# Will this change to a Trainium2 kernel pass its check?

The kernel runs 3 model parts in a row (fnetb, mingru, cerebras) on the 8 cores of one Trainium2 chip. It is written with Tile and Bass and kept as a source tree under src/, which a build step joins into one file. The check builds it, runs it in the instruction-level simulator with the race detector on, and compares the outputs with a reference. The source before the change passes.

## The change

~~~diff
--- a/src/cerebras/dense.py
+++ b/src/cerebras/dense.py
@@ -29,7 +29,7 @@
 def down(core):
     c, mem, out = core, core.mem, core.bank[0][:, 0:192]
     w = c.stream.use(*(f"cd{k}" for k in range(6)))
-    wait(c.PE, *c.late.now)
+    wait(c.PE, *c.last.now)
     c.PE.matmul(out, lhsT=mem["ones"][:], rhs=mem["end_bias"][:], start=True, stop=False)
     for n, (first, last) in enumerate(PARTS):
         wait(c.PE, *c.links.hidden[n].now)
--- a/src/cerebras/heads.py
+++ b/src/cerebras/heads.py
@@ -32,7 +32,7 @@
 def value(core):
     c, mem, out = core, core.mem, ring.take(core, 4)[0:64, 0:384]
     w = c.stream.use(*(f"cv{k}" for k in range(3)))
-    wait(c.PE, *c.late.now)
+    wait(c.PE, *c.last.now)
     c.PE.matmul(out, lhsT=mem["ones"][:, 0:64], rhs=mem["v_bias"][:], start=True, stop=False)
     for k in range(12):
         ins = c.PE.matmul(out, lhsT=mem["h_t"][:, k, :], rhs=w[k // 4][:, k % 4, :], start=False, stop=k == 11)
--- a/src/common/core.py
+++ b/src/common/core.py
@@ -9,16 +9,16 @@
         nc = tc.nc
         self.PE, self.ACT, self.DVE, self.POOL, self.SP = nc.tensor, nc.scalar, nc.vector, nc.gpsimd, nc.sync
         self.pe, self.act, self.dve, self.pool = (Tick(tc, n) for n in ("pe", "act", "dve", "pool"))
-        self.first, self.early, self.small, self.late = (Tick(tc, n) for n in ("first", "early", "small", "late"))
+        self.first, self.early, self.small, self.last = (Tick(tc, n) for n in ("first", "early", "small", "last"))
         self.table = [Tick(tc, f"table{i}") for i in range(7)]
         self.mem = Arena(nc)
         self.bank = self.mem.banks
         self.columns = Columns(self)
         self.stream = Stream(self)
         self.links = Links(self)
-        self.listed = [self.pe, self.act, self.dve, self.pool, self.first, self.early, self.small, self.late]
+        self.listed = [self.pe, self.act, self.dve, self.pool, self.first, self.early, self.small, self.last]
         self.listed += self.table + self.stream.ticks
-        self.together = [self.first, self.early, self.small, self.late, *self.table]
+        self.together = [self.first, self.early, self.small, self.last, *self.table]
         self.free = {}
         self.marks = {}
         self.evacuated = [[] for _ in range(8)]
--- /dev/null
+++ b/src/common/held.py
@@ -0,0 +1,15 @@
+def held(eng, value, most):
+    reg = eng.alloc_register()
+    eng.reg_mov(reg, value)
+    return eng.snap(reg, donate=True).with_bounds(min_val=0, max_val=most)
+class Places:
+    def __init__(self, eng, rank):
+        half = rank % 2
+        self.first = {n: held(eng, half * n, n) for n in (6, 12)}
+        self.second = {n: held(eng, (1 - half) * n, n) for n in (6, 12)}
+        self.entering = held(eng, half * 24 + rank // 2, 27)
+class Late:
+    def __init__(self, eng, rank):
+        late = (rank + 6) // 8
+        self.count, self.column = held(eng, late * 16, 16), held(eng, late * 128, 128)
+
--- a/src/mingru/carry.py
+++ b/src/mingru/carry.py
@@ -2,9 +2,8 @@
 from src.common.tick import wait
 A = mybir.AluOpType
 def in_order(core, tile, width):
-    half = core.rank % 2
-    flat = tile[:].rearrange("p s c -> p (s c)")
-    return flat[:, bass.ds(half * width, width)], flat[:, bass.ds((1 - half) * width, width)]
+    flat, places = tile[:].rearrange("p s c -> p (s c)"), core.places
+    return flat[:, bass.ds(places.first[width], width)], flat[:, bass.ds(places.second[width], width)]
 def join(core, v):
     c, V, step = core, core.DVE, core.mem["step"]
     first, second = in_order(c, c.mem["last"], 12)
@@ -24,20 +23,20 @@
     c.DVE.memset(mem["joined"][:], 0.0)
     c.cleared = c.dve.by(c.DVE.memset(mem["steps_t"][:, 0, :], 0.0))
     wait(c.POOL, c.dve, v)
-    c.links.gather(c.links.ends, mem["steps_t"][:, 1, :], mem["step_t"][:], pattern="R p f -> S (R p) f")
+    c.links.gather(c.links.ends, mem["steps_t"][:, 1, :], mem["step_t"][:], False, "R p f -> S (R p) f")
     c.holds(c.pe, *c.names("step", "ident32"), bank)
     c.holds(c.dve, mem["step_t"])
     c.holds(c.pool, mem["step_t"])
 def receive(core):
     c, mem, bank = core, core.mem, core.bank[0]
-    late = (c.rank + 6) // 8
-    wait(c.DVE, c.dve, c.cleared)
-    c.DVE.wait_ge(c.links.ends.sem, late * 16)
-    steps = mem["steps_t"][:].rearrange("p s f -> p (s f)")[:, bass.ds(late * 128, 128)]
-    wait(c.PE, c.dve, c.dve.by(c.DVE.tensor_copy(mem["picked"][:], steps)))
+    wait(c.POOL, c.dve, c.cleared)
+    c.POOL.wait_ge(c.links.ends.sem, c.late.count)
+    steps = mem["steps_t"][:].rearrange("p s f -> p (s f)")[:, bass.ds(c.late.column, 128)]
+    wait(c.PE, c.pool, c.pool.by(c.POOL.tensor_copy(mem["picked"][:], steps)))
     v = c.pe.by(c.PE.transpose(bank[:, 0:96], mem["picked"][:], mem["ident32"][0:96, 0:96]))
     c.holds(c.pe, mem["picked"], mem["ident32"], bank)
-    c.holds(c.dve, mem["steps_t"], mem["picked"])
+    c.holds(c.pool, mem["steps_t"], mem["picked"])
+    c.holds(c.dve, mem["steps_t"])
     return v
 def combine(core, received):
     c, V, out, joined = core, core.DVE, core.mem["carries"], core.mem["joined"]
@@ -49,7 +48,7 @@
     wait(V, c.dve, v)
     v = c.dve.by(V.tensor_tensor_scan(out[:], joined[:, 1, :], joined[:, 0, :], 0.0, op0=A.mult, op1=A.add))
     wait(V, c.dve, v)
-    entering = out[:, bass.ds(c.rank % 2 * 24 + c.rank // 2, 6, step=4)]
+    entering = out[:, bass.ds(c.places.entering, 6, step=4)]
     first, second = in_order(c, c.mem["carry"], 6)
     ends, _ = in_order(c, c.mem["last"], 12)
     V.tensor_copy(first, entering)
--- a/src/mingru/out.py
+++ b/src/mingru/out.py
@@ -8,7 +8,7 @@
     if s == 0:
         terms.append((mem["ident"][:], lambda h: mem["keep"][:, 384 * h : 384 * h + 384], None))
         if bias:
-            terms.append((mem["ones"][:], lambda h: mem[bias][:, 384 * h : 384 * h + 384], c.late.now))
+            terms.append((mem["ones"][:], lambda h: mem[bias][:, 384 * h : 384 * h + 384], c.last.now))
     counts = sums.product(c, s, terms)
     c.holds(c.pe, mem["hidden"])
     if s == 0:
--- a/src/mingru/trail.py
+++ b/src/mingru/trail.py
@@ -1,22 +1,27 @@
 from concourse import mybir
 from src.common.tick import wait
 A = mybir.AluOpType
+POOLED = 4
 def prepare(core, sided):
-    c, mem, V = core, core.mem, core.DVE
-    wait(V, c.act, sided)
-    for f in range(6):
-        for name in ("product", "state"):
-            t = mem[name][:, f, :]
-            v = c.dve.by(V.tensor_tensor(t, t, mem["side"][:, f, :], op=A.mult))
-    c.holds(c.dve, *c.names("product", "state", "side"))
-    return v
+    c, mem, counts = core, core.mem, []
+    for eng, tick, chunks in ((c.DVE, c.dve, range(POOLED)), (c.POOL, c.pool, range(POOLED, 6))):
+        wait(eng, c.act, sided)
+        for f in chunks:
+            for name in ("product", "state"):
+                t = mem[name][:, f, :]
+                ins = eng.tensor_tensor(t, t, mem["side"][:, f, :], op=A.mult)
+        counts.append(tick.by(ins))
+        c.holds(tick, *c.names("product", "state", "side"))
+    return counts
 def trail(core, carried, prepared):
     c, mem, V = core, core.mem, core.DVE
-    wait(V, c.dve, max(carried, prepared))
+    wait(V, c.dve, max(carried, prepared[0]))
     counts = {}
     for s in (1, 0):
         at = slice(128 * s, 128 * s + 128)
         for f in range(6):
+            if f == POOLED:
+                wait(V, c.pool, prepared[1])
             ins = V.scalar_tensor_tensor(mem["hidden"][:, f, at], mem["product"][:, f, at], mem["carry"][:, s, f : f + 1], mem["state"][:, f, at], op0=A.mult, op1=A.add)
             counts[s, f] = c.dve.by(ins)
     c.holds(c.dve, *c.names("product", "state", "carry", "hidden"))
--- a/src/plan.py
+++ b/src/plan.py
@@ -19,7 +19,7 @@
     first = (("gain_row", "fnetb_g_b0"), ("bias_row", "fnetb_b_b0"), ("down_bias", "fnetb_b_m0down"))
     last = (("out_bias", "mingru_b_o"), ("v_bias", "cerebras_b_v"), ("o_bias", "cerebras_b_o"), ("end_bias", "cerebras_b_down"))
     early_rows = core.columns.loads(0) + [lambda v=v: consts.put(core, core.early, *v) for v in first]
-    small = core.columns.loads(1) + [lambda v=v: consts.put(core, core.late, *v) for v in last]
+    small = core.columns.loads(1) + [lambda v=v: consts.put(core, core.last, *v) for v in last]
     tables, up, down, gates, sides = fnetb.tables(ins), fnetb.up(ins), fnetb.down(ins), mingru.gates(ins), mingru.sides(ins)
     gated, gated_down, heads, dense = mingru.up(ins), mingru.down(ins), cerebras.heads(ins), cerebras.dense(ins)
     first, y, o = [*up, *down, *keys(0, 2), *gates[:1]], sides[:3], sides[3:]
--- a/src/schedule.py
+++ b/src/schedule.py
@@ -6,6 +6,7 @@
 from src.common.arena import BF
 from src.common.core import Core
 from src.common.flip import flip
+from src.common.held import Late, Places
 from src.common.ready import preload, spare, warm
 from src.common.tick import wait, waits
 from src.fnetb import angles, columns, config as fnetb, down, finish, tables, tokens, up
@@ -17,7 +18,7 @@
     plan.stream(c)
     c.turned, c.keys, c.pairs, c.scanned = [], Keys(c), 0, [0, 0]
     c.parts = [[c.nc.dram_tensor(f"gather{i}{n}", [256, 768], BF) for n in range(4)] for i in (0, 1)]
-    c.last = c.nc.dram_tensor("gather2", [128, 1536], BF)
+    c.third = c.nc.dram_tensor("gather2", [128, 1536], BF)
     with c.section("all layers"):
         fnet_layer(c)
         gates_part(c)
@@ -25,7 +26,7 @@
         attention(c, hand_over(c))
         dense_part(c)
     stores = [(outs[i][256 * n : 256 * n + 256, :], part[:, :]) for i, parts in enumerate(c.parts) for n, part in enumerate(parts)]
-    for some in (stores[:1], stores[1:7], stores[7:], [(outs[2][:, :], c.last[:, :])]):
+    for some in (stores[:1], stores[1:7], stores[7:], [(outs[2][:, :], c.third[:, :])]):
         store(c, some)
 def store(c, pairs):
     for arm in c.tc.SwitchCoreId([mybir.EngineType.SP], n=128):
@@ -41,7 +42,8 @@
     tables.load(c)
     c.stream.pump()
     consts.build(c)
-    c.rank = c.DVE.partition_id()
+    c.places = Places(c.DVE, c.DVE.partition_id())
+    c.late = Late(c.POOL, c.POOL.partition_id())
     warm(c, 36)
     c.links.greet(c.table[1].now)
     spare(c)
@@ -103,8 +105,10 @@
     carry.exchange(c, joined)
     c.stream.pump()
     prepared = trail.prepare(c, sided)
-    c.keys.flip("aaaaaaaaaa")
-    counts = trail.trail(c, carry.combine(c, carry.receive(c)), prepared)
+    c.keys.flip("aaaaaa")
+    received = carry.receive(c)
+    c.keys.flip("aaaa")
+    counts = trail.trail(c, carry.combine(c, received), prepared)
     warm(c, 10)
     c.stream.pump()
     product = lambda s: out.product(c, s, "go", 6, lambda f: (c.dve, counts[s, f]), "out_bias")
@@ -177,5 +181,5 @@
     dense.up(c, ready)
     c.holds(c.pool, c.parts[1][3])
     warm(c, 24)
-    last.finish(c, dense.down(c), c.last)
+    last.finish(c, dense.down(c), c.third)
 
~~~

## Review

The change renames core.late to core.last, adds register-held values for rank, and moves part of trail.prepare and carry.receive to POOL. This look asks which lines of src/ use rank, late, last, places or third, so that a name left behind by the renaming would show.

~~~text
$ grep -rnE '\.(rank|late|last|places|third)\b|"(late|last)"|getattr|setattr' src
src/schedule.py:20:    c.last = c.nc.dram_tensor("gather2", [128, 1536], BF)
src/schedule.py:28:    for some in (stores[:1], stores[1:7], stores[7:], [(outs[2][:, :], c.last[:, :])]):
src/schedule.py:44:    c.rank = c.DVE.partition_id()
src/schedule.py:180:    last.finish(c, dense.down(c), c.last)
src/common/core.py:12:        self.first, self.early, self.small, self.late = (Tick(tc, n) for n in ("first", "early", "small", "late"))
src/common/core.py:19:        self.listed = [self.pe, self.act, self.dve, self.pool, self.first, self.early, self.small, self.late]
src/common/core.py:21:        self.together = [self.first, self.early, self.small, self.late, *self.table]
src/common/stream.py:41:        return lambda: setattr(self, "depth", depth)
src/plan.py:22:    small = core.columns.loads(1) + [lambda v=v: consts.put(core, core.late, *v) for v in last]
src/mingru/plan.py:7:    "last": ("values", LATER + 22528, (128, 2, 12), F32),
src/mingru/scan.py:15:    V.tensor_copy(mem["last"][:, :, 6:12], at_end("product"))
src/mingru/scan.py:16:    v = c.dve.by(V.tensor_copy(mem["last"][:, :, 0:6], at_end("state")))
src/mingru/scan.py:17:    c.holds(c.dve, *c.names("product", "state", "last"))
src/mingru/out.py:11:            terms.append((mem["ones"][:], lambda h: mem[bias][:, 384 * h : 384 * h + 384], c.late.now))
src/mingru/carry.py:5:    half = core.rank % 2
src/mingru/carry.py:10:    first, second = in_order(c, c.mem["last"], 12)
src/mingru/carry.py:16:    c.holds(c.dve, step, c.mem["last"])
src/mingru/carry.py:33:    late = (c.rank + 6) // 8
src/mingru/carry.py:52:    entering = out[:, bass.ds(c.rank % 2 * 24 + c.rank // 2, 6, step=4)]
src/mingru/carry.py:54:    ends, _ = in_order(c, c.mem["last"], 12)
src/mingru/carry.py:59:    c.holds(c.dve, out, joined, *c.names("carry", "last"), c.bank[0])
src/cerebras/dense.py:32:    wait(c.PE, *c.late.now)
src/cerebras/heads.py:35:    wait(c.PE, *c.late.now)
src/build.py:6:module's names by string (globals(), getattr on a module), assignments to another module's names.
src/build.py:52:            if ours and (n not in self.tree.body or getattr(n, "level", 0)):
src/build.py:85:        at = f"{path_of(self.name)}:{getattr(n, 'lineno', 0)}"
src/build.py:116:            outer = [*a.defaults, *filter(None, a.kw_defaults), *getattr(n, "decorator_list", ())]
src/build.py:117:            outer += [x for x in (*(y.annotation for y in args), getattr(n, "returns", None)) if x]
~~~

The grep listed the late readers in heads, dense, out, plan and core, all of which the change renames. This look asks how the whole of src/mingru/carry.py orders exchange, receive and combine.

~~~text
$ cat -n src/mingru/carry.py | sed -n '1,62p'
1	from concourse import bass, mybir
2	from src.common.tick import wait
3	A = mybir.AluOpType
4	def in_order(core, tile, width):
5	    half = core.rank % 2
6	    flat = tile[:].rearrange("p s c -> p (s c)")
7	    return flat[:, bass.ds(half * width, width)], flat[:, bass.ds((1 - half) * width, width)]
8	def join(core, v):
9	    c, V, step = core, core.DVE, core.mem["step"]
10	    first, second = in_order(c, c.mem["last"], 12)
11	    two = lambda ap: ap.rearrange("p (k f) -> p k f", k=2)
12	    wait(V, c.dve, v)
13	    v = c.dve.by(V.tensor_tensor(two(step[:]), two(first), second[:, 6:12].unsqueeze(1).broadcast_to([128, 2, 6]), op=A.mult))
14	    wait(V, c.dve, v)
15	    v = c.dve.by(V.tensor_tensor(step[:, 0:6], step[:, 0:6], second[:, 0:6], op=A.add))
16	    c.holds(c.dve, step, c.mem["last"])
17	    return v
18	def exchange(core, v):
19	    c, mem, bank = core, core.mem, core.bank[0]
20	    wait(c.PE, c.dve, v)
21	    w = c.pe.by(c.PE.transpose(bank[0:12, 0:128], mem["step"][:], mem["ident32"][:]))
22	    wait(c.DVE, c.pe, w)
23	    v = c.dve.by(c.DVE.tensor_copy(mem["step_t"][:], bank[0:12, 0:128]))
24	    c.DVE.memset(mem["joined"][:], 0.0)
25	    c.cleared = c.dve.by(c.DVE.memset(mem["steps_t"][:, 0, :], 0.0))
26	    wait(c.POOL, c.dve, v)
27	    c.links.gather(c.links.ends, mem["steps_t"][:, 1, :], mem["step_t"][:], pattern="R p f -> S (R p) f")
28	    c.holds(c.pe, *c.names("step", "ident32"), bank)
29	    c.holds(c.dve, mem["step_t"])
30	    c.holds(c.pool, mem["step_t"])
31	def receive(core):
32	    c, mem, bank = core, core.mem, core.bank[0]
33	    late = (c.rank + 6) // 8
34	    wait(c.DVE, c.dve, c.cleared)
35	    c.DVE.wait_ge(c.links.ends.sem, late * 16)
36	    steps = mem["steps_t"][:].rearrange("p s f -> p (s f)")[:, bass.ds(late * 128, 128)]
37	    wait(c.PE, c.dve, c.dve.by(c.DVE.tensor_copy(mem["picked"][:], steps)))
38	    v = c.pe.by(c.PE.transpose(bank[:, 0:96], mem["picked"][:], mem["ident32"][0:96, 0:96]))
39	    c.holds(c.pe, mem["picked"], mem["ident32"], bank)
40	    c.holds(c.dve, mem["steps_t"], mem["picked"])
41	    return v
42	def combine(core, received):
43	    c, V, out, joined = core, core.DVE, core.mem["carries"], core.mem["joined"]
44	    steps = c.bank[0][:, 0:72].rearrange("p (g h k) -> p h k g", g=3, h=2)
45	    wait(V, c.pe, received)
46	    for k in (0, 1):
47	        to = joined[:, k, :].rearrange("p (h f g) -> p h f g", h=2, g=4)[:, :, :, 1:4]
48	        v = c.dve.by(V.tensor_copy(to, steps[:, :, 6 * k : 6 * k + 6]))
49	    wait(V, c.dve, v)
50	    v = c.dve.by(V.tensor_tensor_scan(out[:], joined[:, 1, :], joined[:, 0, :], 0.0, op0=A.mult, op1=A.add))
51	    wait(V, c.dve, v)
52	    entering = out[:, bass.ds(c.rank % 2 * 24 + c.rank // 2, 6, step=4)]
53	    first, second = in_order(c, c.mem["carry"], 6)
54	    ends, _ = in_order(c, c.mem["last"], 12)
55	    V.tensor_copy(first, entering)
56	    v = c.dve.by(V.tensor_tensor(second, entering, ends[:, 6:12], op=A.mult))
57	    wait(V, c.dve, v)
58	    v = c.dve.by(V.tensor_tensor(second, second, ends[:, 0:6], op=A.add))
59	    c.holds(c.dve, out, joined, *c.names("carry", "last"), c.bank[0])
60	    return v
~~~

Carry shows steps_t copied by DVE after a wait on links.ends at 16 for late cores. This look asks which files define the links, the ticks, the gather and the holds, and where partition_id or wait_ge are used in src/.

~~~text
$ grep -rnE '^class |def gather|def holds|def by|def wait|partition_id|wait_ge|c\.POOL\.|def fan_out|def to_root' src
src/schedule.py:44:    c.rank = c.DVE.partition_id()
src/common/arena.py:5:class Arena:
src/common/core.py:6:class Core:
src/common/core.py:29:    def holds(self, tick, *tensors):
src/common/core.py:34:class Section:
src/common/stream.py:17:class Load:
src/common/stream.py:21:class Stream:
src/common/tick.py:1:class Tick:
src/common/tick.py:5:    def by(self, ins, k=1):
src/common/tick.py:15:def wait(eng, tick, value):
src/common/tick.py:17:        eng.wait_ge(tick.sem, value - tick.base)
src/common/tick.py:19:def waits(eng, pairs):
src/common/columns.py:7:class Columns:
src/common/exchange.py:16:class Links:
src/common/exchange.py:32:        for arm in c.POOL.switch_core_id(n=ARMS):
src/common/exchange.py:33:            c.POOL.remote_dma(theirs, mine, arrived.sem, read.sem, **route(arm, arm.logical % 8 ^ 1))
src/common/exchange.py:36:        return c.pool.by(c.POOL.nop())
src/common/exchange.py:37:    def gather(self, arrived, theirs, mine, settle=True, pattern="R p f -> S p R f"):
src/common/exchange.py:47:        for arm in c.POOL.switch_core_id(n=ARMS):
src/common/exchange.py:52:                    c.POOL.wait_ge(self.read.sem, after[rank])
src/common/exchange.py:57:        return c.pool.by(c.POOL.nop())
src/common/exchange.py:62:    def fan_out(self, arrived, theirs, mine, await_=()):
src/common/exchange.py:68:                G.wait_ge(tick.sem, 8)
src/common/exchange.py:72:    def to_root(self, i, theirs, mine):
src/common/exchange.py:75:        return self.arms(send, lambda rank: G.wait_ge(arrived.sem, 96) if rank == 0 else None)
src/common/exchange.py:83:            c.POOL.wait_ge(self.hello.sem, 16)
src/common/exchange.py:85:                c.POOL.nop().then_inc(self.calm.sem, 1)
src/fnetb/tables.py:5:    pids = {c.SP: c.SP.partition_id(), c.ACT: c.ACT.partition_id()}
src/mingru/carry.py:35:    c.DVE.wait_ge(c.links.ends.sem, late * 16)
src/cerebras/plan.py:18:def by_fours(source):
src/cerebras/keys.py:4:class Keys:
src/build.py:43:class Module:
~~~

The grep placed gather in src/common/exchange.py. This look asks what gather with settle False does on POOL there.

~~~text
$ cat -n src/common/exchange.py | sed -n '1,80p'
1	from concourse.libnrt import PhysicalAddress
2	from concourse.replica_groups import get_dma_mask_from_physical, logical_to_physical_core_id
3	from src.common.tick import Tick, wait
4	ARMS = 128
5	def route(arm, rank):
6	    there = PhysicalAddress.from_phys(logical_to_physical_core_id(arm.logical - arm.logical % 8 + rank))
7	    return dict(pid=there.pnc, routing_id=there.rid, dma_engine_mask=get_dma_mask_from_physical(arm.pa.phys, there.phys))
8	def engines(to):
9	    return bin(to["dma_engine_mask"]).count("1")
10	def share_out(arm, rank):
11	    to, narrow = route(arm, rank), min(route(arm, r)["dma_engine_mask"] for r in range(8))
12	    if to["dma_engine_mask"] != narrow:
13	        to["dma_engine_mask"] &= ~narrow
14	    assert engines(to) == 8, to
15	    return to
16	class Links:
17	    def __init__(self, core):
18	        tick = lambda name: Tick(core.tc, name, fresh=True)
19	        self.core = core
20	        self.sent, self.lent, self.cast, self.read = (tick(n) for n in ("sent", "lent", "cast", "read"))
21	        self.pair, self.shared = ([tick(f"{n}{e}") for e in range(4)] for n in ("pair", "shared"))
22	        self.ends, self.mix, self.x = (tick(n) for n in ("ends_in", "mix_in", "x_in"))
23	        self.hidden = [tick(f"hidden_in{n}") for n in range(4)]
24	        self.rows, self.stats, self.slices = (tick(n) for n in ("rows_in", "stats_in", "slices_in"))
25	        self.calm = tick("calm")
26	        self.hello = tick("hello")
27	        self.root = [tick(f"root{i}") for i in range(3)]
28	        self.reads = dict.fromkeys(range(8), 0)
29	        self.waited = dict.fromkeys(range(8), 0)
30	    def to_pair(self, arrived, read, theirs, mine):
31	        c = self.core
32	        for arm in c.POOL.switch_core_id(n=ARMS):
33	            c.POOL.remote_dma(theirs, mine, arrived.sem, read.sem, **route(arm, arm.logical % 8 ^ 1))
34	        arrived.arrives(16)
35	        read.arrives(16)
36	        return c.pool.by(c.POOL.nop())
37	    def gather(self, arrived, theirs, mine, settle=True, pattern="R p f -> S p R f"):
38	        c, G = self.core, self.core.POOL
39	        G.remote_dma_broadcast_einops(theirs, mine, arrived.sem, self.cast.sem, repeat=pattern)
40	        self.cast.arrives(G.remote_dma_broadcast_local_sem_inc)
41	        arrived.arrives(16)
42	        if settle:
43	            wait(G, *self.cast.now)
44	        c.pool.by(G.nop())
45	    def arms(self, send, landed=None):
46	        c, after = self.core, dict(self.reads)
47	        for arm in c.POOL.switch_core_id(n=ARMS):
48	            rank = arm.logical % 8
49	            after[rank] = self.reads[rank] + send(arm, rank)
50	            if landed:
51	                if after[rank] > self.waited[rank]:
52	                    c.POOL.wait_ge(self.read.sem, after[rank])
53	                landed(rank)
54	        self.reads = after
55	        if landed:
56	            self.waited = dict(after)
57	        return c.pool.by(c.POOL.nop())
58	    def transfer(self, arm, rank, arrived, theirs, mine, by=route):
59	        to = by(arm, rank)
60	        self.core.POOL.remote_dma(theirs, mine, arrived.sem, self.read.sem, **to)
61	        return engines(to)
62	    def fan_out(self, arrived, theirs, mine, await_=()):
63	        G, transfer = self.core.POOL, self.transfer
64	        def send(arm, rank):
65	            return sum(transfer(arm, r, arrived, theirs, mine(r), share_out) for r in range(8)) if rank == 0 else 0
66	        def landed(rank):
67	            for tick in await_:
68	                G.wait_ge(tick.sem, 8)
69	        return self.arms(send, landed if await_ else None)
70	    def calm_down(self):
71	        self.arms(lambda arm, rank: 0, lambda rank: self.core.POOL.nop().then_inc(self.calm.sem, 1) if rank else None)
72	    def to_root(self, i, theirs, mine):
73	        G, arrived = self.core.POOL, self.root[i]
74	        send = lambda arm, rank: self.transfer(arm, 0, arrived, theirs(rank), mine)
75	        return self.arms(send, lambda rank: G.wait_ge(arrived.sem, 96) if rank == 0 else None)
76	    def greet(self, after):
77	        c, t = self.core, self.core.mem["hello"]
78	        v = c.dve.by(c.DVE.memset(t[:, 0:8], 0.0))
79	        wait(c.POOL, c.dve, v)
80	        wait(c.POOL, *after)
~~~

Gather with settle False leaves cast unwaited. The first grep placed the tile last of MinGRU in src/mingru/plan.py line 7. This look asks where picked, steps_t, step_t, product, state, side and carry lie in memory.

~~~text
$ cat -n src/mingru/plan.py | sed -n '1,50p'
1	from src.common.arena import BF, F32
2	LATER = 24576
3	TENSORS = {
4	    "state": ("values", LATER, (128, 6, 256), F32), "product": ("values", LATER + 6144, (128, 6, 256), F32),
5	    "decay": ("values", LATER + 12288, (128, 4, 128), F32), "drop": ("values", LATER + 14336, (128, 4, 128), F32),
6	    "feed": ("values", LATER + 16384, (128, 4, 128), F32), "side": ("values", LATER + 18432, (128, 6, 256), BF),
7	    "last": ("values", LATER + 22528, (128, 2, 12), F32),
8	    "step": ("values", LATER + 22624, (128, 12), F32), "carries": ("values", LATER + 23072, (128, 48), F32),
9	    "carry": ("values", LATER + 23328, (128, 2, 6), F32), "joined": ("values", LATER + 23392, (128, 2, 48), F32),
10	    "step_t": ("act", 35680, (12, 128), F32), "steps_t": ("act", 31584, (96, 2, 128), F32), "picked": ("act", 32608, (96, 128), F32), "opened": ("act", 3072, (128, 2, 256), BF),
11	    "forget_bias": ("const", 5376, (128, 12), F32), "out_bias": ("const", 3840, (1, 768), BF),
12	}
13	def pairs(ins, name):
14	    return ins[name].rearrange("(k c p) d -> k p c d", p=128, c=2)
15	def gates(ins):
16	    w = {n: pairs(ins, f"mingru_w_{n}") for n in "fu"}
17	    return [(f"g{n}{k}", w[n][k], (128, 2, 768), 2) for k in range(3) for n in "fu"]
18	def sides(ins):
19	    return [(f"g{n}{k}", pairs(ins, f"mingru_w_{n}")[k], (128, 2, 768), 2) for n in "yo" for k in range(3)]
20	def up(ins):
21	    w = {n: ins[f"mingru_w_m{m}"].rearrange("(k c p) d -> k p c d", p=128, c=3) for n, m in (("mg", "gate"), ("mu", "up"))}
22	    return [(f"{n}{k}", w[n][k], (128, 3, 1024), 4) for k in range(2) for n in ("mg", "mu")]
23	def down(ins):
24	    return [(f"md{k}", pairs(ins, "mingru_w_mdown")[k], (128, 2, 768), 2) for k in range(4)]
~~~

Where the other act and values tiles lie is still unseen. This look asks which tiles of src/ are placed in the act region, to find what shares bytes with picked at 32608, steps_t at 31584 and step_t at 35680.

~~~text
$ grep -rnE '\("act", |\("values", [A-Z0-9]' src
src/common/shared.py:3:    "xt0": ("act", 0, (128, 2, 6, 128), BF), "xt1": ("act", 3072, (128, 2, 6, 128), BF), "hidden": ("act", 6144, (128, 12, 256), BF),
src/common/shared.py:4:    "send": ("act", 12288, (128, 768), BF), "rows": ("act", 13824, (128, 768), BF), "keep": ("act", 15360, (128, 768), BF),
src/common/shared.py:5:    **{f"recv{e}": ("act", 16896 + 1536 * e, (128, 768), BF) for e in range(4)},
src/common/shared.py:6:    "stat": ("act", 39424, (128, 8), F32), "raw": ("act", 39456, (128, 12), F32), "spare": ("act", 39520, (128, 8), F32),
src/common/shared.py:7:    "square_sums": ("act", 39552, (128, 2), F32), "diag": ("act", 13824, (128, 128), BF),
src/fnetb/plan.py:4:    "cos_t": ("values", 0, (128, 2, 1024), BF), "sin_t": ("values", 4096, (128, 2, 1024), BF), "x_cols": ("values", 8192, (128, 8, 384), BF),
src/fnetb/plan.py:5:    "angles": ("values", 14336, (128, 8, 512), BF), "x_rows": ("values", LATER, (128, 768), BF), "mixed": ("values", LATER + 3072, (128, 3, 512), BF),
src/fnetb/plan.py:6:    "gain_rows": ("values", LATER + 6144, (128, 768), BF), "bias_rows": ("values", LATER + 7680, (128, 768), BF),
src/fnetb/plan.py:7:    "wide": ("values", LATER + 9216, (128, 768), F32), "gain_row": ("act", 23040, (1, 768), BF), "bias_row": ("act", 24576, (1, 768), BF),
src/mingru/plan.py:4:    "state": ("values", LATER, (128, 6, 256), F32), "product": ("values", LATER + 6144, (128, 6, 256), F32),
src/mingru/plan.py:5:    "decay": ("values", LATER + 12288, (128, 4, 128), F32), "drop": ("values", LATER + 14336, (128, 4, 128), F32),
src/mingru/plan.py:6:    "feed": ("values", LATER + 16384, (128, 4, 128), F32), "side": ("values", LATER + 18432, (128, 6, 256), BF),
src/mingru/plan.py:7:    "last": ("values", LATER + 22528, (128, 2, 12), F32),
src/mingru/plan.py:8:    "step": ("values", LATER + 22624, (128, 12), F32), "carries": ("values", LATER + 23072, (128, 48), F32),
src/mingru/plan.py:9:    "carry": ("values", LATER + 23328, (128, 2, 6), F32), "joined": ("values", LATER + 23392, (128, 2, 48), F32),
src/mingru/plan.py:10:    "step_t": ("act", 35680, (12, 128), F32), "steps_t": ("act", 31584, (96, 2, 128), F32), "picked": ("act", 32608, (96, 128), F32), "opened": ("act", 3072, (128, 2, 256), BF),
src/cerebras/plan.py:5:    "flipped_keys": ("keys", 0, (128, 192, 128), BF), "values": ("values", 0, (128, 48, 512), BF),
src/cerebras/plan.py:6:    "row_in": ("act", 16896, (64, 768), BF), "rows_in": ("act", 23040, (64, 768), BF), "stat_in": ("act", 39584, (64, 8), F32),
src/cerebras/plan.py:7:    "all_mix": ("act", 26112, (128, 8, 192), BF),
src/cerebras/plan.py:8:    "all_x": ("act", 18432, (128, 8, 102), F32), "x_sent": ("act", 29600, (128, 102), F32), "h_t": ("act", 3072, (128, 12, 64), BF), "q_t": ("act", 4608, (128, 192), BF),
src/cerebras/plan.py:9:    "k_t": ("act", 4992, (128, 192), BF), "qk": ("act", 5376, (128, 192), F32), "new_v": ("act", 36608, (64, 384), BF),
src/cerebras/plan.py:10:    "spread": ("act", 37376, (64, 3, 64), BF), "scores": ("act", 0, (128, 192), F32), "weights": ("act", 768, (64, 384), BF),
src/cerebras/plan.py:11:    "fourfold": ("act", 23040, (64, 3, 4, 128), BF), "weights_t": ("act", 34656, (128, 4, 192), BF), "mix_t": ("act", 36192, (128, 192), BF),
src/cerebras/plan.py:12:    "x_own": ("act", 37760, (128, 192), F32), "end_bias": ("act", 30368, (1, 192), BF),
src/cerebras/plan.py:13:    "x_slice": ("act", 30752, (128, 192), BF), "peak": ("act", 31136, (64, 16), F32), "y_own": ("act", 31200, (128, 192), BF),
src/cerebras/plan.py:14:    "wide_rows": ("act", 31584, (128, 1536), BF), "h2_t": ("act", 0, (128, 12, 128), BF), "hidden3": ("act", 3072, (128, 6, 128), BF),
src/cerebras/plan.py:15:    "all_hidden0": ("act", 6144, (128, 8, 128), BF), "all_hidden1": ("act", 8192, (128, 8, 256), BF),
src/cerebras/plan.py:16:    "all_hidden2": ("act", 12288, (128, 8, 256), BF), "all_hidden3": ("act", 16384, (128, 8, 128), BF),
~~~

The grep gave act tiles and, in src/cerebras/plan.py line 5, a tile named values that covers the bytes of state, product and side. This look asks in src/plan.py what loads go over those bytes.

~~~text
$ cat -n src/plan.py | sed -n '1,60p'
1	from src.cerebras import config as cerebras_config
2	from src.cerebras import plan as cerebras
3	from src.common import columns, consts, shared
4	from src.fnetb import config as fnetb_config
5	from src.fnetb import plan as fnetb
6	from src.fnetb.tables import load_rows
7	from src.mingru import config as mingru_config
8	from src.mingru import plan as mingru
9	def place(core):
10	    for table in (consts.PLAN, columns.PLAN, shared.PLAN, fnetb.TENSORS, mingru.TENSORS, cerebras.TENSORS):
11	        core.mem.plan(table)
12	    core.columns.list(core.early, fnetb_config.COLUMNS)
13	    core.columns.list(core.small, mingru_config.COLUMNS + cerebras_config.COLUMNS)
14	def stream(core):
15	    ins, values = core.ins, core.mem["values"]
16	    keys = lambda first, last: cerebras.keys(ins, first, last)
17	    early = lambda a, b: cerebras.values(ins, values, a, b, "values, first half")
18	    later = lambda a, b: cerebras.values(ins, values, a, b, "values, second half")
19	    first = (("gain_row", "fnetb_g_b0"), ("bias_row", "fnetb_b_b0"), ("down_bias", "fnetb_b_m0down"))
20	    last = (("out_bias", "mingru_b_o"), ("v_bias", "cerebras_b_v"), ("o_bias", "cerebras_b_o"), ("end_bias", "cerebras_b_down"))
21	    early_rows = core.columns.loads(0) + [lambda v=v: consts.put(core, core.early, *v) for v in first]
22	    small = core.columns.loads(1) + [lambda v=v: consts.put(core, core.late, *v) for v in last]
23	    tables, up, down, gates, sides = fnetb.tables(ins), fnetb.up(ins), fnetb.down(ins), mingru.gates(ins), mingru.sides(ins)
24	    gated, gated_down, heads, dense = mingru.up(ins), mingru.down(ins), cerebras.heads(ins), cerebras.dense(ins)
25	    first, y, o = [*up, *down, *keys(0, 2), *gates[:1]], sides[:3], sides[3:]
26	    rows = [*tables, *early_rows, lambda: load_rows(core), *(row for pair in zip(first, small) for row in pair), *first[len(small) :]]
27	    rows += [*gates[1:], *keys(2, 4), *y, *o, *keys(4, 7), *gated[:2], *early(0, 2), *keys(7, 10), *gated[2:], *gated_down, *early(2, 8)]
28	    rows += [*keys(10, 16), *later(8, 13), *heads, *later(13, 16), *dense[:-4], ("calm",), *dense[-4:]]
29	    core.stream.list(rows)
~~~

src/plan.py streams the later loads into values. This look asks where each free and marks entry is set.

~~~text
$ grep -rnE '\.free\[|\.marks|values, (first|second)|waits\(|settle|gather\(' src
src/schedule.py:162:    waits(c.PE, {tick.name: (tick, n) for tick, n in c.stream.placed}.values())
src/common/flip.py:13:    waits(c.PE, ready)
src/common/core.py:23:        self.marks = {}
src/common/stream.py:53:            if row[0] in c.marks:
src/common/stream.py:54:                wait(c.SP, *c.marks[row[0]])
src/common/stream.py:55:            return row[0] in c.marks
src/common/stream.py:58:        self.placed += self.fly(row[3], row[1], row[2], c.free[row[4]])
src/common/stream.py:66:            waits(c.SP, free)
src/common/stream.py:86:        waits(self.core.PE, last.values())
src/common/tick.py:19:def waits(eng, pairs):
src/common/ring.py:3:    waits(core.PE, core.evacuated[i])
src/common/exchange.py:37:    def gather(self, arrived, theirs, mine, settle=True, pattern="R p f -> S p R f"):
src/common/exchange.py:42:        if settle:
src/common/exchange.py:87:        c.marks["calm"] = (self.calm, self.calm.arrives(1))
src/fnetb/tokens.py:29:    c.free["values, first half"] = [c.pe.now]
src/fnetb/columns.py:6:    waits(c.PE, ready)
src/fnetb/up.py:13:        waits(c.PE, ready[slot])
src/plan.py:17:    early = lambda a, b: cerebras.values(ins, values, a, b, "values, first half")
src/plan.py:18:    later = lambda a, b: cerebras.values(ins, values, a, b, "values, second half")
src/mingru/gates.py:19:    waits(c.PE, ready)
src/mingru/trail.py:23:    c.free["values, second half"] = [c.dve.now]
src/mingru/up.py:12:        waits(c.PE, ready[slot])
src/mingru/carry.py:27:    c.links.gather(c.links.ends, mem["steps_t"][:, 1, :], mem["step_t"][:], pattern="R p f -> S (R p) f")
src/cerebras/mix.py:24:    waits(c.POOL, [c.links.sent.now, c.links.lent.now])
src/cerebras/mix.py:27:    c.links.gather(c.links.mix, mem["all_mix"][:], mem["mix_t"][:])
src/cerebras/dense.py:10:    waits(c.PE, ready)
src/cerebras/dense.py:24:        c.links.gather(c.links.hidden[n], theirs[:], mine, settle=n == 3)
src/cerebras/scores.py:10:        waits(c.PE, c.evacuated[i])
src/cerebras/heads.py:11:    waits(c.PE, ready)
src/cerebras/out.py:28:    c.links.gather(c.links.x, mem["all_x"][:], x[:])
~~~

trail.py line 23 frees the values bytes after the DVE trail, which waits for POOL. The unsettled broadcast of step_t is still open. This look asks who touches weights_t, wide_rows, steps_t and cast.

~~~text
$ grep -rnE 'weights_t|wide_rows|steps?_t\b|\.cast|"picked"' src
src/common/exchange.py:20:        self.sent, self.lent, self.cast, self.read = (tick(n) for n in ("sent", "lent", "cast", "read"))
src/common/exchange.py:39:        G.remote_dma_broadcast_einops(theirs, mine, arrived.sem, self.cast.sem, repeat=pattern)
src/common/exchange.py:40:        self.cast.arrives(G.remote_dma_broadcast_local_sem_inc)
src/common/exchange.py:43:            wait(G, *self.cast.now)
src/mingru/plan.py:10:    "step_t": ("act", 35680, (12, 128), F32), "steps_t": ("act", 31584, (96, 2, 128), F32), "picked": ("act", 32608, (96, 128), F32), "opened": ("act", 3072, (128, 2, 256), BF),
src/mingru/carry.py:23:    v = c.dve.by(c.DVE.tensor_copy(mem["step_t"][:], bank[0:12, 0:128]))
src/mingru/carry.py:25:    c.cleared = c.dve.by(c.DVE.memset(mem["steps_t"][:, 0, :], 0.0))
src/mingru/carry.py:27:    c.links.gather(c.links.ends, mem["steps_t"][:, 1, :], mem["step_t"][:], pattern="R p f -> S (R p) f")
src/mingru/carry.py:29:    c.holds(c.dve, mem["step_t"])
src/mingru/carry.py:30:    c.holds(c.pool, mem["step_t"])
src/mingru/carry.py:36:    steps = mem["steps_t"][:].rearrange("p s f -> p (s f)")[:, bass.ds(late * 128, 128)]
src/mingru/carry.py:37:    wait(c.PE, c.dve, c.dve.by(c.DVE.tensor_copy(mem["picked"][:], steps)))
src/mingru/carry.py:38:    v = c.pe.by(c.PE.transpose(bank[:, 0:96], mem["picked"][:], mem["ident32"][0:96, 0:96]))
src/mingru/carry.py:39:    c.holds(c.pe, mem["picked"], mem["ident32"], bank)
src/mingru/carry.py:40:    c.holds(c.dve, mem["steps_t"], mem["picked"])
src/cerebras/mix.py:15:                lhsT, rhs = mem["values"][:, q, 128 * s : 128 * s + 128], mem["weights_t"][:, s, 4 * q : 4 * q + 4]
src/cerebras/mix.py:19:    c.holds(c.pe, *c.names("new_v", "spread", "values", "weights_t"), out)
src/cerebras/widen.py:7:    c, mem, x, rows = core, core.mem, core.mem["all_x"], core.mem["wide_rows"]
src/cerebras/widen.py:26:            ins = c.PE.matmul(c.bank[j][:, 128 * i : 128 * i + 128], lhsT=mem["wide_rows"][:, at : at + 128], rhs=mem["ident"][:], start=True, stop=True)
src/cerebras/widen.py:36:    c.holds(c.pe, *c.names("wide_rows", "ident"), *c.bank[0:4])
src/cerebras/plan.py:11:    "fourfold": ("act", 23040, (64, 3, 4, 128), BF), "weights_t": ("act", 34656, (128, 4, 192), BF), "mix_t": ("act", 36192, (128, 192), BF),
src/cerebras/plan.py:14:    "wide_rows": ("act", 31584, (128, 1536), BF), "h2_t": ("act", 0, (128, 12, 128), BF), "hidden3": ("act", 3072, (128, 6, 128), BF),
src/cerebras/weights.py:45:        out = mem["weights_t"][:, 2 * half : 2 * half + 2, :]
src/cerebras/weights.py:48:    c.holds(c.dve, *c.names("weights_t", "quarter"), c.bank[0], c.bank[3])
~~~

The earlier list of gathers names src/cerebras/mix.py line 27 as the next after carry.py that settles. This look asks what mix does on POOL and when, relative to the writer of weights_t.

~~~text
$ cat -n src/cerebras/mix.py | sed -n '1,45p'
1	from src.common.tick import wait, waits
2	def new(core, spread, valued):
3	    c, mem = core, core.mem
4	    wait(c.PE, c.dve, spread)
5	    wait(c.PE, c.act, valued)
6	    for i in range(3):
7	        to = c.bank[1][:, 0:192].rearrange("p (b h) -> p h b", h=3)[:, i]
8	        c.PE.matmul(to, lhsT=mem["new_v"][:, 128 * i : 128 * i + 128], rhs=mem["spread"][:, i, :], start=i == 0, stop=False, skip_group_check=True)
9	def cached(core, ready):
10	    c, mem, out = core, core.mem, core.bank[1]
11	    for half in (0, 1):
12	        wait(c.PE, c.dve, ready[half])
13	        for q in range(48):
14	            for s in (2 * half, 2 * half + 1):
15	                lhsT, rhs = mem["values"][:, q, 128 * s : 128 * s + 128], mem["weights_t"][:, s, 4 * q : 4 * q + 4]
16	                ins = c.PE.matmul(out[:, 4 * q : 4 * q + 4], lhsT=lhsT, rhs=rhs, start=False, stop=q == 47 and s == 3, skip_group_check=True)
17	    wait(c.DVE, c.pe, c.pe.by(ins))
18	    v = c.dve.by(c.DVE.tensor_copy(mem["mix_t"][:], out[:, 0:192]))
19	    c.holds(c.pe, *c.names("new_v", "spread", "values", "weights_t"), out)
20	    c.holds(c.dve, mem["mix_t"], out)
21	    return v
22	def exchange(core, mixed):
23	    c, mem = core, core.mem
24	    waits(c.POOL, [c.links.sent.now, c.links.lent.now])
25	    wait(c.POOL, *c.links.ends.now)
26	    wait(c.POOL, c.dve, mixed)
27	    c.links.gather(c.links.mix, mem["all_mix"][:], mem["mix_t"][:])
28	    c.holds(c.pool, mem["mix_t"], mem["all_mix"])
~~~

No line shown waits on cast between carry.py line 27 and mix.py line 27, and mix.py line 25 waits for ends on POOL, ahead of POOL's wait for mix_t at line 26. This look asks what the DVE writer of weights_t in src/cerebras/weights.py waits for.

~~~text
$ cat -n src/cerebras/weights.py | sed -n '1,50p'
1	from concourse import mybir
2	from src.common import softmax
3	from src.common.tick import wait
4	from src.cerebras.config import SCALE
5	A = mybir.AluOpType
6	COPY = mybir.ActivationFunctionType.Copy
7	def rows(core, scored, new):
8	    c, mem, peak = core, core.mem, core.mem["peak"]
9	    wait(c.PE, c.dve, scored)
10	    for i in range(3):
11	        lhsT = mem["scores"][:].rearrange("p (b h) -> p h b", h=3)[:, i]
12	        ins = c.PE.transpose(c.bank[3][0:64, 128 * i : 128 * i + 128], lhsT, mem["ident32"][:])
13	    v = c.pe.by(ins)
14	    ready = [(c.pe, v), (c.pe, new)]
15	    r = softmax.exponentials(c, c.bank[3][0:64, 0:384], c.bank[2][0:64, 0:3], mem["weights"], peak, ready, SCALE)
16	    wait(c.DVE, c.dve, r)
17	    wait(c.ACT, c.dve, r)
18	    out, source = mem["fourfold"], mem["weights"][:].rearrange("p (i s n) -> p i s n", i=3, s=4)
19	    for i in range(3):
20	        to = out[:, i].rearrange("p s (f n) -> p s f n", f=4)
21	        inp = source[:, i].unsqueeze(2).broadcast_to([64, 4, 4, 32])
22	        if i == 2:
23	            a = c.act.by(c.ACT.activation(to, inp, COPY, scale=peak[:, 6 + i : 7 + i]))
24	        else:
25	            d = c.dve.by(c.DVE.tensor_scalar(to, inp, peak[:, 6 + i : 7 + i], None, op0=A.mult))
26	    w = c.dve.by(c.DVE.tensor_tensor(peak[:, 12:15], peak[:, 9:12], peak[:, 6:9], op=A.mult))
27	    wait(c.DVE, c.dve, w)
28	    for i in range(3):
29	        s = c.dve.by(c.DVE.tensor_scalar(mem["spread"][:, i, :], mem["ident"][0:64, 0:64], peak[:, 12 + i : 13 + i], None, op0=A.mult))
30	    c.holds(c.pe, *c.names("scores", "ident32"), c.bank[3])
31	    c.holds(c.act, mem["weights"], peak, out, c.bank[3])
32	    c.holds(c.dve, mem["weights"], peak, out, *c.names("spread", "ident"), c.bank[2], c.bank[3])
33	    return d, a, s
34	def columns(core, d, a):
35	    c, mem, counts = core, core.mem, []
36	    wait(c.PE, c.dve, d)
37	    wait(c.PE, c.act, a)
38	    mask = mem["quarter"][:].unsqueeze(1).broadcast_to([128, 2, 192])
39	    for half, bank in enumerate((c.bank[0], c.bank[3])):
40	        for s in (0, 1):
41	            for i in range(3):
42	                to = bank[:, 192 * s : 192 * s + 192].rearrange("p (b h) -> p h b", h=3)[:, i]
43	                ins = c.PE.matmul(to, lhsT=mem["fourfold"][:, i, 2 * half + s, :], rhs=mem["ident"][0:64, 0:64], start=True, stop=True)
44	        wait(c.DVE, c.pe, c.pe.by(ins))
45	        out = mem["weights_t"][:, 2 * half : 2 * half + 2, :]
46	        counts.append(c.dve.by(c.DVE.tensor_tensor(out, bank[:, 0:384].rearrange("p (s f) -> p s f", s=2), mask, op=A.mult)))
47	    c.holds(c.pe, *c.names("fourfold", "ident"), c.bank[0], c.bank[3])
48	    c.holds(c.dve, *c.names("weights_t", "quarter"), c.bank[0], c.bank[3])
49	    return counts
~~~

The attention part of src/schedule.py is still unseen. This look asks whether any POOL work or cross-core wait stands there ahead of the weights and before mix.exchange.

~~~text
$ cat -n src/schedule.py | sed -n '143,182p'
143	def attention(c, arrived):
144	    mem = c.mem
145	    send_rows(c, 1)
146	    c.stream.pump()
147	    c.keys.flip("aaaaaaadadad")
148	    assert c.keys.n == BANKS
149	    c.stream.pump()
150	    normalized = intake.normalize(c, arrived)
151	    warm(c, 24)
152	    ready = intake.flip(c, normalized)
153	    warm(c, 12)
154	    q, k = heads.query_and_key(c, ready)
155	    preload(c, F.Exp)
156	    multiplied = scores.multiply(c, q, k)
157	    scored = scores.cached(c, c.keys, q)
158	    new = scores.new(c, multiplied)
159	    c.stream.pump()
160	    d, a, spread = weights.rows(c, scored, new)
161	    v = heads.value(c)
162	    waits(c.PE, {tick.name: (tick, n) for tick, n in c.stream.placed}.values())
163	    ready = weights.columns(c, d, a)
164	    mix.new(c, spread, v)
165	    mixed = mix.cached(c, ready)
166	    preload(c, F.Gelu_apprx_tanh)
167	    mix.exchange(c, mixed)
168	    c.holds(c.pool, c.parts[0][0])
169	def dense_part(c):
170	    output.exchange(c, output.project(c))
171	    c.holds(c.pool, *c.parts[0][1:], *c.parts[1][:3])
172	    c.links.calm_down()
173	    c.stream.pump()
174	    warm(c, 90)
175	    ready = widen.flip(c, widen.normalize(c))
176	    warm(c, 20)
177	    dense.up(c, ready)
178	    c.holds(c.pool, c.parts[1][3])
179	    warm(c, 24)
180	    last.finish(c, dense.down(c), c.last)
~~~

Weights.py line 46 writes weights_t on DVE after PE counts, and lines 143 to 167 of schedule.py show no cast wait ahead of it. What is left is whether weights_t over step_t is reported as a data race.

## Verdict

1. The change renames late, holds rank values in registers, moves two trail chunks and the picked copy to POOL, and passes settle False in carry.py.
2. POOL's product and state work follows its exchange wait on DVE (carry.py 26); trail waits for POOL before chunk 4, and trail.py 23 frees the values bytes on DVE afterwards. These lines close that overwrite.
3. The picked copy carries its own pool increment, PE waits for it, and the DVE clears are ordered through POOL's wait on cleared. This is closed.
4. Register bounds fit: 27 + 5 * 4 = 47 within 48 columns, 128 + 128 = 256.
5. The broadcast of step_t was settled by POOL's wait on cast (exchange.py 43). Now the next cast wait is in mix.exchange's gather. The step_t bytes start at 35680; weights_t covers 34656 + 4 * 192 * 2 = 36192, so they overlap. DVE writes weights_t at weights.py 46, before mix_t and so before that wait. Ranks 0 and 1 have count 0 in receive, and the ends wait at mix.py 25 stands on POOL, not on DVE. No line read orders the broadcast's read before this write.
6. This weighs most: a data race on step_t and weights_t, likely reported although the DMA would long be done. The detector's exact rule was not read.

Forecast: data race.

## The check

~~~text
tile_stack_fnetb_mingru_cerebras.py: 51 modules, 1703 lines
E   concourse.bass_interp.WorkerRaceCondition: Worker process crashed during simulation: 1 (exit code 1), 2 (exit code 1), 3 (exit code 1), 4 (exit code 1), 5 (exit code 1), 6 (exit code 1), 7 (exit code 1), 8 (exit code 1)
E   Worker 1 raised bass_rust.RaceCondition: Single-core race (core 0)
E   WRITE(timed_kernel/weights_t_166) without proper synchronization with prior op READ(timed_kernel/step_t_139) that updates cast to 16, but this WRITE only waited on cast >= 0. The prior op reads the source of core 0's remote-DMA group 6: 8 of 8 directions arrived; core 0 semaphore 134: arrival value 2, this WRITE is ordered after 0; core 4 semaphore 134: arrival value 12, this WRITE is ordered after 0; core 6 semaphore 134: arrival value 12, this WRITE is ordered after 0; core 7 semaphore 134: arrival value 12, this WRITE is ordered after 0; core 1 semaphore 134: arrival value 12, this WRITE is ordered after 0; core 5 semaphore 134: arrival value 12, this WRITE is ordered after 0; core 2 semaphore 134: arrival value 14, this WRITE is ordered after 0; core 3 semaphore 134: arrival value 14, this WRITE is ordered after 0 (semaphore values counted in increments since the start of the program).
E   Prior Instruction I-3489 :  PL RemoteDMABroadcastHostgenTriggerAnt wait:S[dve]>=84 out=[dt.float32@timed_kernel/steps_t_140_set+128:[[256, 96], [1, 128]]] in=[dt.float32@timed_kernel/step_t_139_set:[[128, 12], [1, 128]]] contiguous_bytes=512 remote_sem=134 remote_sem_name=ends_in local_sem_update=SyncUpdate(sync_type='semaphore', id=124, ant_name='cast', update_mode='sem-add-imm', update_value=16, update_reg=None) src_stride_d=0 src_stride_i=262144 src_stride_j=0 dst_stride_s=3145728 dst_stride_i=262144 dst_stride_j=0 dim_i=12 dim_j=1 dst_shared=False cce=0 cce_dtype=0 replica_group_size=8 port_peer_only=False  layer=timed_kernel
E   Current Instruction I-7372 : DVE TensorTensor wait:S[pe]>=130 out=[dt.bfloat16@timed_kernel/weights_t_166_set+384:[[768, 128], [1, 384]]] in=[dt.float32@bank3_set:[[512, 128], [1, 384]], dt.bfloat16@timed_kernel/quarter_148_set:[[192, 128], [0, 2], [1, 192]]] op=AluOpType.mult  update:S[dve]++1 layer=timed_kernel
E   Prior READ AP: PhysicalAccessPattern(ap=[[128, 12], [1, 128]], offset=0, dtype=dt.float32, dynamic_ap_info=None, memref='timed_kernel/step_t_139', memsetref='timed_kernel/step_t_139_set', shape_register=None, bass_ap=None)
E   Current WRITE AP: PhysicalAccessPattern(ap=[[768, 128], [1, 384]], offset=384, dtype=dt.bfloat16, dynamic_ap_info=None, memref='timed_kernel/weights_t_166', memsetref='timed_kernel/weights_t_166_set', shape_register=None, bass_ap=None)
E   Shadow view of prior READ:728
E   Shadow view of current WRITE:1804
E   Prior Instruction Traceback:
E     File "test_sim_stack_fnetb_mingru_cerebras.py", line 1161, in test_tile_stack_fnetb_mingru_cerebras
E       _rtest()
E     File "test_sim_stack_fnetb_mingru_cerebras.py", line 867, in test_tile_stack_fnetb_mingru_cerebras
E       _ret = tile_stack_fnetb_mingru_cerebras_kernel(tc, ins, outs)
E     File "src/main.py:17, in tile_stack_fnetb_mingru_cerebras_kernel
E       schedule__run(tc, ins, outs)
E     File "src/schedule.py:24, in schedule__run
E       schedule__gates_part(c)
E     File "src/schedule.py:105, in schedule__gates_part
E       mingru_carry__exchange(c, joined)
E     File "src/mingru/carry.py:26, in mingru_carry__exchange
E       c.links.gather(c.links.ends, mem["steps_t"][:, 1, :], mem["step_t"][:], False, "R p f -> S (R p) f")
E     File "src/common/exchange.py:39, in gather
E       G.remote_dma_broadcast_einops(theirs, mine, arrived.sem, self.cast.sem, repeat=pattern)
E     File "concourse/bass.py", line 830, in remote_dma_broadcast_einops
E   Current Instruction Traceback:
E     File "test_sim_stack_fnetb_mingru_cerebras.py", line 1161, in test_tile_stack_fnetb_mingru_cerebras
E       _rtest()
E     File "test_sim_stack_fnetb_mingru_cerebras.py", line 867, in test_tile_stack_fnetb_mingru_cerebras
E       _ret = tile_stack_fnetb_mingru_cerebras_kernel(tc, ins, outs)
E     File "src/main.py:17, in tile_stack_fnetb_mingru_cerebras_kernel
E       schedule__run(tc, ins, outs)
E     File "src/schedule.py:26, in schedule__run
E       schedule__attention(c, schedule__hand_over(c))
E     File "src/schedule.py:167, in schedule__attention
E       ready = cerebras_weights__columns(c, d, a)
E     File "src/cerebras/weights.py:46, in cerebras_weights__columns
E       counts.append(c.dve.by(c.DVE.tensor_tensor(out, bank[:, 0:384].rearrange("p (s f) -> p s f", s=2), mask, op=cerebras_weights__A.mult)))
E   caused by RuntimeError: in instruction I-7372: OpDebugInfo(OpDebugInfoData { op_name: None, tensorizer_id: None, filename: Some("tile_stack_fnetb_mingru_cerebras.py"), lineno: Some(1008), bass_funcname: Some("cerebras_weights__columns"), kernel_name: Some("test_tile_stack_fnetb_mingru_cerebras:timed_kernel"), 
E   (The other workers' errors are in this exception's `raised`, and on stderr.)
1 failed
~~~

## Finding the cause

The detector named the read of step_t by the broadcast and the DVE write of weights_t at weights.py line 46, as weighed. This look asks whether check.log names any other pair of accesses from the other workers.

~~~text
$ grep -rnE 'without proper synchronization|SemaphoreRace|uninitialized|potentially conflicting|deadlock' check.log
543:E   WRITE(timed_kernel/weights_t_166) without proper synchronization with prior op READ(timed_kernel/step_t_139) that updates cast to 16, but this WRITE only waited on cast >= 0. The prior op reads the source of core 0's remote-DMA group 6: 8 of 8 directions arrived; core 0 semaphore 134: arrival value 2, this WRIT
~~~

Whether another cast wait exists besides exchange.py line 43 decides the place of a cure. This look asks which lines of the changed src/ use cast or links.ends, and thus which engines wait for them.

~~~text
$ grep -rnE 'links\.ends|\.cast\b|settle' src
src/common/exchange.py:20:        self.sent, self.lent, self.cast, self.read = (tick(n) for n in ("sent", "lent", "cast", "read"))
src/common/exchange.py:37:    def gather(self, arrived, theirs, mine, settle=True, pattern="R p f -> S p R f"):
src/common/exchange.py:39:        G.remote_dma_broadcast_einops(theirs, mine, arrived.sem, self.cast.sem, repeat=pattern)
src/common/exchange.py:40:        self.cast.arrives(G.remote_dma_broadcast_local_sem_inc)
src/common/exchange.py:42:        if settle:
src/common/exchange.py:43:            wait(G, *self.cast.now)
src/mingru/carry.py:26:    c.links.gather(c.links.ends, mem["steps_t"][:, 1, :], mem["step_t"][:], False, "R p f -> S (R p) f")
src/mingru/carry.py:33:    c.POOL.wait_ge(c.links.ends.sem, c.late.count)
src/cerebras/mix.py:25:    wait(c.POOL, *c.links.ends.now)
src/cerebras/dense.py:24:        c.links.gather(c.links.hidden[n], theirs[:], mine, settle=n == 3)
~~~

The tile wide_rows at 31584 covers the bytes of steps_t and picked, which other cores' broadcasts and POOL now use. This look asks what the writer of wide_rows in src/cerebras/widen.py waits for.

~~~text
$ cat -n src/cerebras/widen.py | sed -n '1,37p'
1	from src.common import norm
2	from src.common.arena import BF
3	from src.common.flip import gained
4	from src.common.tick import wait
5	from src.cerebras.config import EPS, MLP_BIAS, MLP_GAIN
6	def normalize(core):
7	    c, mem, x, rows = core, core.mem, core.mem["all_x"], core.mem["wide_rows"]
8	    for eng in (c.DVE, c.ACT):
9	        wait(eng, *c.links.x.now)
10	    v = norm.aggregate(c, x[:, :, 96:102], EPS, True)
11	    wait(c.ACT, c.dve, v)
12	    wait(c.DVE, c.dve, v)
13	    ready = []
14	    for j, (scale, tick) in enumerate([(norm.on_dve, c.dve)] * 3 + [(norm.on_act, c.act)]):
15	        to = rows[:, 384 * j : 384 * j + 384].rearrange("p (r d) -> p r d", r=2)
16	        ready.append((tick, scale(c, to, x[:, 2 * j : 2 * j + 2, 0:96].bitcast(BF), True)))
17	    for tick in (c.dve, c.act):
18	        c.holds(tick, x, rows, mem["stat"])
19	    return ready
20	def flip(core, ready):
21	    c, mem, flipped = core, core.mem, {}
22	    for j in (0, 3, 1, 2):
23	        wait(c.PE, *ready[j])
24	        for i in range(3):
25	            at = 384 * j + 128 * i
26	            ins = c.PE.matmul(c.bank[j][:, 128 * i : 128 * i + 128], lhsT=mem["wide_rows"][:, at : at + 128], rhs=mem["ident"][:], start=True, stop=True)
27	        flipped[j] = c.pe.by(ins)
28	    for j in (0, 3, 1, 2):
29	        eng, tick = (c.ACT, c.act) if j >= 2 else (c.DVE, c.dve)
30	        wait(eng, c.pe, flipped[j])
31	        for i in range(3):
32	            k = 3 * j + i
33	            ins = gained(c, j >= 2, mem["h2_t"][:, k, :], c.bank[j][:, 128 * i : 128 * i + 128], c.columns.col(MLP_GAIN, k), c.columns.col(MLP_BIAS, k))
34	        tick.by(ins)
35	        c.holds(tick, mem["h2_t"], mem["cols"], c.bank[j])
36	    c.holds(c.pe, *c.names("wide_rows", "ident"), *c.bank[0:4])
37	    return [c.dve.now, c.act.now]
~~~

The log prints one report, worker 1's, on the step_t read and the weights_t write, and cast is waited only at exchange.py line 43; widen.py waits for x arrivals. The question is whether a DVE wait on cast before the weights_t writes is enough.

RaceCondition names the DVE TensorTensor of src/cerebras/weights.py line 46, which writes weights_t, against the read of step_t by the broadcast issued at src/mingru/carry.py line 26; that read ends with cast at 16, while the write waited for cast at 0. step_t lies at 35680 in act, and weights_t starts at 34656 and is 4 * 192 * 2 = 1536 bytes long, so it reaches 36192. The change passes False for settle in carry.py line 26, which removes POOL's wait on cast at src/common/exchange.py line 43. The next settled gather is in src/cerebras/mix.py line 27, after mix_t and thus after the write. The patch lets DVE wait for cast just before weights_t is written, so POOL keeps running after the broadcast.

~~~diff
--- a/src/cerebras/weights.py
+++ b/src/cerebras/weights.py
@@ -36,6 +36,7 @@
     wait(c.PE, c.dve, d)
     wait(c.PE, c.act, a)
     mask = mem["quarter"][:].unsqueeze(1).broadcast_to([128, 2, 192])
+    wait(c.DVE, *c.links.cast.now)
     for half, bank in enumerate((c.bank[0], c.bank[3])):
         for s in (0, 1):
             for i in range(3):
~~~

The check likely passes: DVE waits for cast at 16, which the ends broadcast alone can have met by then, because the mix broadcast is issued after mix_t. The report on step_t and weights_t should be gone, and no further race is expected.

~~~text
tile_stack_fnetb_mingru_cerebras.py: 51 modules, 1704 lines
Relative error of output 0 in the simulator: 3.646e-03
Relative error of output 1 in the simulator: 6.453e-03
Relative error of output 2 in the simulator: 7.492e-03
1 passed
~~~

## Why

The change passes False for settle in src/mingru/carry.py line 26, so POOL skips the wait on cast at src/common/exchange.py line 43 after issuing the broadcast that reads step_t. step_t starts at 35680 in act, inside weights_t, which spans 34656 to 36192. The next settled gather, in src/cerebras/mix.py line 27, comes after the weights_t writes of src/cerebras/weights.py line 46. RaceCondition named a DVE write of that line against the broadcast's read: the read updates cast to 16, but the write had waited only for 0. Adding a DVE wait on cast ahead of those writes, and nothing else, made the check pass, with settle still False.

In these runs, weights_t written over step_t's bytes raced where no wait on cast preceded the write, and held where POOL waited after the broadcast or DVE waited before the write.

Read before the verdict: src/mingru/carry.py:1-62, src/common/exchange.py:1-80, src/mingru/plan.py:1-50, src/plan.py:1-60, src/cerebras/mix.py:1-45, src/cerebras/weights.py:1-50, src/schedule.py:143-182.
